# Will this change to a Trainium2 kernel pass its check?

The kernel runs 3 model parts in a row (aimv2, helium, llama1b) on the 8 cores of one Trainium2 chip. It is written with Tile and Bass and kept as a source tree under src/, which a build step joins into one file. The check builds it, runs it in the instruction-level simulator with the race detector on, and compares the outputs with a reference. The source before the change passes.

## The change

~~~diff
--- a/src/common/arena.py
+++ b/src/common/arena.py
@@ -20,12 +20,12 @@
     rows=(0, 1, 2, 3), q=4, k=5, v=6, table=7,
     scores=(0, 1, 2, 3), weights=(4, 7), mix=(5, 6), project=(7, 1, 2, 3),
     gate=(4, 4, 6, 4), up=(5, 5, 7, 5), hidden=(0, 1), down=((6, 7), (2, 3), (2, 3), (2, 3)),
-    fold=(2, 6, 2, 2), out=(2, 3, 0, 3),
+    fold=(2, 6, 2, 0), out=(2, 3, 0, 3),
 )
 HELIUM = SimpleNamespace(
     norm=(1, 0), raw=(6, 6, 4), swapped=(7, 7, 5), scores=((6, 7), (6, 7), (4, 5)), weights=(0, 1), project=(2, 6, 7),
 )
-LLAMA1B = SimpleNamespace(chain=3, qkv=2, past=2, values=2, keys=(4, 5))
+LLAMA1B = SimpleNamespace(chain=3, qkv=2, past=2, values=2, keys=(2, 3, 4, 5))
 class Arena:
     def __init__(self, nc, stack):
         self.nc = nc
--- a/src/helium/loads.py
+++ b/src/helium/loads.py
@@ -8,11 +8,13 @@
         src = k.ins[f"helium_w_{name}"][first : first + 1024, :].rearrange("(k p) c -> p k c", p=P)
         loads.append((w, w[:, :, c : c + n], src))
     return loads
-def load_angles(k, b, after):
+def load_angles(k, b):
     loads = [(raw, raw[:], k.ins[name][:, :].rearrange("(t p) c -> p t c", p=P)) for raw, name in ((b.cosn, "helium_cos"), (b.sinn, "helium_sin"))]
-    k.stream.load("load_angles", loads, after=after)
+    k.stream.load("load_angles", loads)
 def load_front(k, b, after):
-    k.stream.load("load_helium", rows(k, b, 0) + rows(k, b, 1), after=after)
+    low, high = rows(k, b, 0), rows(k, b, 1)
+    k.stream.load("load_helium", low[:1] + high, after=after)
+    k.stream.load("load_helium_kv", low[1:], queue="scalar", after=after)
 def load_back(k, b, after):
     src = k.ins["helium_w_o"][:, :].rearrange("(k p) c -> p k c", p=P)
     k.stream.load("load_helium_o", pieces(b.wo, b.wo[:], src, 8), after=after)
--- a/src/llama1b/cache.py
+++ b/src/llama1b/cache.py
@@ -19,5 +19,5 @@
     lane.over(bank, c.keysT)
 def steps(k, c):
     act, dve = (k.act, k.nc.scalar.copy), (k.dve, k.nc.vector.tensor_copy)
-    return [(turn, c, 2 * i, BANKS[i % 2], *(act, dve)[i % 2]) for i in range(4)]
+    return [(turn, c, 2 * i, BANKS[i], *(act, dve)[i % 2]) for i in range(4)]
 
--- a/src/llama1b/plan.py
+++ b/src/llama1b/plan.py
@@ -16,16 +16,14 @@
     "xs": ([P, 2, SEQS], BF16),
     "ownT": ([SEQS, QUARTERS, P], BF16),
     "mixq": ([P, QUARTERS, HEAD], BF16),
+    "trigr": ([SEQS, 2, 2, 32], F32),
 }
-FRONT = {
+TURN_A = {"turnA": ([SEQS, HEADS + 1, HEAD], F32), "vnew": ([SEQS, HEAD], BF16)}
+TURN_B = {"turnB": ([SEQS, HEADS + 1, HEAD], F32), "knew": ([P, SEQS], BF16)}
+TURNED = {"turned": ([SEQS, HEADS + 1, HEAD], BF16)}
+SPREAD = {
+    "spread": ([P, PAIRS * (ROWS + 8)], BF16),
     "trig": ([SEQS, 2, 2, 32], F32),
-    "trigr": ([SEQS, 2, 2, 32], F32),
-    "turnA": ([SEQS, HEADS + 1, HEAD], F32),
-    "turnB": ([SEQS, HEADS + 1, HEAD], F32),
-    "turned": ([SEQS, HEADS + 1, HEAD], BF16),
-    "spread": ([P, PAIRS * (ROWS + 8)], BF16),
-    "knew": ([P, SEQS], BF16),
-    "vnew": ([SEQS, HEAD], BF16),
 }
 TAIL = {
     "sq": ([P, KT, SEQS], BF16),
@@ -47,9 +45,12 @@
         self.at = {}
         self.lay(CACHE, arena.ENTRY, arena.ENTRY_END)
         self.lay(FRONT_A, arena.TWIN2, arena.TWIN2_END)
-        self.lay(FRONT_B, arena.WEIGHTS1, arena.WEIGHTS1 + 6 * arena.K)
+        self.lay(SPREAD, self.lay(FRONT_B, arena.WEIGHTS1, arena.WEIGHTS1 + 4 * arena.K), arena.WEIGHTS1 + 6 * arena.K)
         self.lay(BACK, arena.RECEIVE, arena.RECEIVE + 8 * arena.K)
         self.lay(EARLY, work_at, arena.WORK2_END)
-        self.lay(FRONT, arena.HIDDEN1, arena.HIDDEN1_END)
+        rows = arena.HIDDEN1
+        self.lay(TURN_A, rows, rows + 1408)
+        self.lay(TURN_B, rows + 2 * 1408, rows + 3 * 1408)
+        self.lay(TURNED, rows + 4 * 1408, rows + 4 * 1408 + 704)
         self.lay(TAIL, self.receive(RECEIVE, receive_at, arena.RECEIVE_END), arena.SLAB)
 
--- a/src/llama1b/scores.py
+++ b/src/llama1b/scores.py
@@ -42,7 +42,7 @@
         nc.tensor.matmul(new[0:ROWS, 0:SEQS], c.spread[:, j * ROWS : (j + 1) * ROWS], c.knew[:], start=j == 0, stop=False)
     c.at["scored new"] = pe.add(nc.tensor.matmul(new[0:ROWS, 0:SEQS], ident[0:ROWS, 0:ROWS], k.consts.own_key[:], start=False, stop=True))
     pe.over(c.spread, c.knew, c.keysT, past, new)
-def weights(k, c):
+def exponents(k, c):
     nc, act, dve = k.nc, k.act, k.dve
     past, new = k.bank[PASTS], k.bank[NEW]
     dve.wait(c.at["scored"])
@@ -54,9 +54,11 @@
     act.wait(n)
     act.add(softmax.exponents(nc, c.weights[:, 0:PAST], past[0:ROWS, :], c.nmax[:, 2:3], c.rsum[:, 0:1]))
     n = act.add(softmax.exponents(nc, c.weights[:, PAST:], new[0:ROWS, 0:SEQS], c.nmax[:, 2:3], c.rsum[:, 1:2]))
-    k.give(n, PASTS, NEW)
+    c.at["powered"] = k.give(n, PASTS, NEW)
     act.over(past, new, c.nmax)
-    dve.wait(n)
+def divide(k, c):
+    nc, dve = k.nc, k.dve
+    dve.wait(c.at["powered"])
     n = dve.add(nc.vector.tensor_tensor(c.rsum[:, 2:3], c.rsum[:, 0:1], c.rsum[:, 1:2], ALU.add))
     dve.wait(n)
     c.at["weighed"] = softmax.divide(k, c.weights[:], c.rsum[:, 2:3], c.rinv[:])
--- a/src/schedule.py
+++ b/src/schedule.py
@@ -45,11 +45,11 @@
     return [
         (a_loads.load_entry, a),
         (consts.first,), CUT,
-        (a_loads.load_index,), (a_loads.load_mlp, a),
+        (a_loads.load_index,), (a_loads.load_mlp, a), (h_loads.load_angles, b),
         (warm, 7, 4), (turn, a, 0), (copy, a, 0, dve), (squares, a, 0), (warm, 7, 3), CUT,
         (gains.turn, 7, 1), CUT,
         (turn, a, 1), (copy, a, 1, dve), (squares, a, 1), (turn, a, 2), (copy, a, 2, dve), (squares, a, 2),
-        (turn, a, 3), (copy, a, 3, dve), (squares, a, 3), (warm, 7, 1), (a_norm.roots, a),
+        (turn, a, 3), (copy, a, 3, dve), (squares, a, 3), (warm, 7, 1), (a_norm.roots, a), (l_loads.load_cache, c, "k", [0], []),
         (a_loads.load_own, a),
         (consts.rest,), (h_weights.constants, b), CUT,
     ]
@@ -74,7 +74,7 @@
         (project, a, 1), (send_x1, a, 1), gain(dve, a.wg, range(3)), (mix, a, 0),
         (project, a, 2), (send_x1, a, 2), (send_mix, a, 0), gain(dve, a.wg, range(3, 8)), gain(act, a.wu, range(2)),
         (project, a, 3), (send_x1, a, 3), gain(dve, a.wu, range(4, 8)), gain(act, a.wu, range(2, 4)), (warm, 4, 6),
-        (sq, a, 1, dve), (h_loads.load_angles, b, [a.x1R[1]]), (h_loads.load_front, b, [a.x1R[1]]),
+        (sq, a, 1, dve), (h_loads.load_front, b, [a.x1R[1]]),
         (up, a, 1, 0), (sums, a, 1), (roots, a, 1), (up, a, 1, 1), (activate, a, 1),
         (up, a, 2, 0), (sq, a, 2, dve), (turn, a, 1), (h_weights.twice, b), (sums, a, 2), (roots, a, 2), (warm, 2, 1),
         (down, a, 1, dve, act), (send_down, a, 1),
@@ -91,26 +91,28 @@
     swap, values, table, rotate, own = h_qkv.swap, h_qkv.values, h_norm.table, h_qkv.rotate, h_project.own_columns
     mix = lambda t: [(h_att.mix, b, t, 0), (h_att.mix, b, t, 1), (h_att.send, b, t)]
     return [
-        (sq, a, b, 0, act), (h_loads.load_back, b, [a.zR[0]]), (l_loads.load_queries, c, [a.zR[0]]), (l_loads.load_cache, c, "k", [0], [a.zR[0]]),
+        (sq, a, b, 0, act), (h_loads.load_back, b, [a.zR[0]]), (l_loads.load_queries, c, [a.zR[0]]),
         (products, a, b, 0, 0), (sums, b, 0), (roots, b, 0), (products, a, b, 0, 1), (rounded, b, 0), (values, b, 0), (swap, b, 0), (table, b, 0),
         (turn, a, 3), (rotate, b, 0), (own, a, b, 0), (warm, 4, 3),
         (scores, b, 0, 0), (scores, b, 0, 1), (fold, a, 2), (send_z, a, 2), (warm, 4, 3), (divide, b, 0, 0), (weights, b, 0, 0, dve), (warm, 4, 1),
         (divide, b, 0, 1), (weights, b, 0, 1, dve), (warm, 4, 1), *mix(0),
-        (down, a, 3, dve, act), (send_down, a, 3), (a_up.squares, a, 0, act), (up, a, 0, 0), (a_up.sums, a, 0), (a_up.roots, a, 0), (a_fold.rows, a, 1),
+        (down, a, 3, dve, act), (send_down, a, 3), (a_up.squares, a, 0, act), (up, a, 0, 0), (a_fold.rows, a, 1),
         (sq, a, b, 1, dve), (products, a, b, 1, 0), (sums, b, 1), (roots, b, 1), (products, a, b, 1, 1), (rounded, b, 1), (values, b, 1),
+        (a_up.sums, a, 0), (a_up.roots, a, 0),
         (h_project.run, b, 0), (l_loads.load_front, c, [b.mixR[0]]), (l_loads.load_cache, c, "k", [1], [b.mixR[0]]),
-        (swap, b, 1), (l_enter.pick, b, c), (l_enter.send, c), (table, b, 1), (rotate, b, 1), (own, a, b, 1), (fold, a, 3), (send_z, a, 3),
-        (up, a, 0, 1), (a_up.activate, a, 0), keys[0], (scores, b, 1, 0), (scores, b, 1, 1), (a_fold.rows, a, 2), (a_fold.rows, a, 3),
-        (turn, a, 0), (divide, b, 1, 0), (divide, b, 1, 1), keys[1], (warm, 3, 2),
+        (swap, b, 1), (l_enter.pick, b, c), (l_enter.send, c), (table, b, 1), (rotate, b, 1), (own, a, b, 1),
+        (scores, b, 1, 0), (scores, b, 1, 1), keys[0], (fold, a, 3), (send_z, a, 3), keys[1], (up, a, 0, 1), (a_fold.rows, a, 2),
         (l_enter.gain, c), (l_loads.load_cache, c, "v", [0, 1], [c.xR]), (l_loads.load_back, c, [c.xR]),
-        (l_qkv.products, c, 0), (l_enter.sums, c), (l_enter.roots, c), (l_qkv.tables, c), (l_qkv.scale_tables, c), (l_qkv.products, c, 1),
-        (l_qkv.rotate, c), (weights, b, 1, 0, act), (weights, b, 1, 1, act), keys[2], keys[3], *mix(1), (outputs.send_first, a, b), (outputs.store_first, a, b),
-        (l_scores.spread, c), (warm, 2, 2), (l_scores.scores, c), (sq, a, b, 2, dve), (l_scores.weights, c),
-        (products, a, b, 2, 0), (sums, b, 2), (products, a, b, 2, 1), (rounded, b, 2), (l_mix.turn, c), (roots, b, 2), (values, b, 2), (swap, b, 2),
-        (l_mix.values, c), (table, b, 2), (rotate, b, 2), (own, a, b, 2), (warm, 6, 1), (l_mix.lift, c), (l_mix.send, c),
+        (divide, b, 1, 0), (divide, b, 1, 1), (l_qkv.products, c, 0), (l_enter.sums, c), (l_enter.roots, c), (a_up.activate, a, 0),
+        (l_qkv.tables, c), (l_qkv.scale_tables, c), (l_qkv.products, c, 1),
+        (l_qkv.rotate, c), (weights, b, 1, 0, act), (weights, b, 1, 1, act), keys[2], keys[3],
+        (l_scores.spread, c), *mix(1), (outputs.send_first, a, b), (turn, a, 0), (a_fold.rows, a, 3), (l_scores.scores, c), (sq, a, b, 2, dve),
+        (l_scores.exponents, c), (products, a, b, 2, 0), (sums, b, 2), (roots, b, 2), (products, a, b, 2, 1), (l_scores.divide, c), (rounded, b, 2),
+        (l_mix.turn, c), (table, b, 2), (swap, b, 2), (values, b, 2),
+        (l_mix.values, c), (rotate, b, 2), (own, a, b, 2), (warm, 6, 2), (l_mix.lift, c), (l_mix.send, c),
         (scores, b, 2, 0), (scores, b, 2, 1), (down, a, 0, dve, act), (send_down, a, 0), (divide, b, 2, 0), (divide, b, 2, 1),
-        (weights, b, 2, 0, dve), (weights, b, 2, 1, act), *mix(2), (l_project.run, b, c), (h_project.run, b, 1), (fold, a, 0), (a_fold.rows, a, 0),
-        (warm, 3, 6), (h_project.run, b, 2),
+        (weights, b, 2, 0, dve), (weights, b, 2, 1, act), *mix(2), (outputs.store_first, a, b), (l_project.run, b, c), (h_project.run, b, 1), (fold, a, 0),
+        (a_fold.rows, a, 0), (warm, 3, 2), (h_project.run, b, 2),
         (outputs.send_last, a, b, c), (outputs.store_last, a, b, c),
     ]
 
~~~

## Review

The change moves loads, reorders the schedule, and relays tiles in src/llama1b/plan.py. Which tiles does the llama1b plan lay in each range before the change?

~~~text
$ cat -n src/llama1b/plan.py | sed -n '1,54p'
1	from src.common import arena
2	from src.common.places import Places, per
3	from src.common.types import BF16, CORES, F32, P
4	from src.llama1b.config import HEAD, HEADS, KT, OUT, PAIRS, PAST, QUARTERS, ROWS, SEQS, TILES
5	CACHE = {
6	    **per(2, "kc", [P, SEQS // 2, TILES, HEAD], BF16),
7	    "vc": ([P, SEQS, TILES, HEAD], BF16),
8	    "keysT": ([P, PAIRS, PAST], BF16),
9	}
10	FRONT_A = {"wq": ([P, KT, HEADS * HEAD], BF16)}
11	FRONT_B = {"wkv": ([P, CORES, 2, 2, HEAD], BF16)}
12	BACK = {"wo": ([P, KT, OUT], BF16)}
13	EARLY = {
14	    "cosn": ([SEQS, 32], BF16),
15	    "sinn": ([SEQS, 32], BF16),
16	    "xs": ([P, 2, SEQS], BF16),
17	    "ownT": ([SEQS, QUARTERS, P], BF16),
18	    "mixq": ([P, QUARTERS, HEAD], BF16),
19	}
20	FRONT = {
21	    "trig": ([SEQS, 2, 2, 32], F32),
22	    "trigr": ([SEQS, 2, 2, 32], F32),
23	    "turnA": ([SEQS, HEADS + 1, HEAD], F32),
24	    "turnB": ([SEQS, HEADS + 1, HEAD], F32),
25	    "turned": ([SEQS, HEADS + 1, HEAD], BF16),
26	    "spread": ([P, PAIRS * (ROWS + 8)], BF16),
27	    "knew": ([P, SEQS], BF16),
28	    "vnew": ([SEQS, HEAD], BF16),
29	}
30	TAIL = {
31	    "sq": ([P, KT, SEQS], BF16),
32	    "xg": ([P, KT, SEQS], BF16),
33	    "weights": ([ROWS, PAST + SEQS], BF16),
34	    "weightsT": ([P, TILES, ROWS], BF16),
35	    "mixs": ([P, 2, SEQS], BF16),
36	    "ys": ([SEQS, OUT], BF16),
37	    "mean": ([SEQS, 1], F32),
38	    "r": ([SEQS, 1], F32),
39	    "nmax": ([ROWS, 3], F32),
40	    "rsum": ([ROWS, 3], F32),
41	    "rinv": ([ROWS, 1], F32),
42	}
43	RECEIVE = {"xR": ([P, CORES, 2, SEQS], BF16), "mixR": ([P, CORES, 2, SEQS], BF16), "yN": ([SEQS, CORES, OUT], BF16)}
44	class Plan(Places):
45	    def __init__(self, arena_, work_at, receive_at):
46	        super().__init__(arena_, "l_")
47	        self.at = {}
48	        self.lay(CACHE, arena.ENTRY, arena.ENTRY_END)
49	        self.lay(FRONT_A, arena.TWIN2, arena.TWIN2_END)
50	        self.lay(FRONT_B, arena.WEIGHTS1, arena.WEIGHTS1 + 6 * arena.K)
51	        self.lay(BACK, arena.RECEIVE, arena.RECEIVE + 8 * arena.K)
52	        self.lay(EARLY, work_at, arena.WORK2_END)
53	        self.lay(FRONT, arena.HIDDEN1, arena.HIDDEN1_END)
54	        self.lay(TAIL, self.receive(RECEIVE, receive_at, arena.RECEIVE_END), arena.SLAB)
~~~

The old plan lays CACHE, kc0 first, from ENTRY. Where does the aimv2 plan lay its tiles, and may they lie in the same bytes?

~~~text
$ cat -n src/aimv2/plan.py | sed -n '1,71p'
1	from src.aimv2.config import HIDDEN, KT, PARTS, STEP, TILES, TOKENS
2	from src.common import arena
3	from src.common.places import Places, per
4	from src.common.types import BF16, CORES, F32, P
5	ENTRY = {
6	    **per(TILES, "x", [P, KT * P], BF16),
7	    **per(2, "junk", [P, KT * P], BF16),
8	    "diag": ([P, 2, TILES, P], BF16),
9	    "table": ([P, TOKENS], F32),
10	}
11	TURNED = {"hT": ([P, KT, TOKENS], BF16)}
12	SQUARES = per(TILES, "sq", [P, KT, P], BF16)
13	WEIGHTS = {
14	    **per(PARTS, "w1", [P, 2, STEP, P], BF16),
15	    "w1v": ([P, KT, P], BF16),
16	    "wo": ([P, KT, P], BF16),
17	    "wg": ([P, KT, HIDDEN], BF16),
18	    "wu": ([P, KT, HIDDEN], BF16),
19	    "wd": ([P, 3, KT * P], BF16),
20	}
21	SOFTMAX = {**per(TILES, "P", [P, TOKENS], BF16), **per(TILES, "PT", [P, TILES, P], BF16)}
22	HEADS = {
23	    "qT": ([P, TOKENS], BF16),
24	    "kT": ([P, TOKENS], BF16),
25	    "v": ([P, TILES, P], BF16),
26	}
27	ROWS = {
28	    **per(2, "tanh", [P, HIDDEN], F32),
29	    **per(2, "gate", [P, HIDDEN], F32),
30	    **per(2, "hid", [P, HIDDEN], BF16),
31	}
32	WORK = {
33	    "xs": ([P, TILES, P], BF16),
34	    **per(TILES, "mixs", [P, P], BF16),
35	    **per(TILES, "x1f", [P, P], F32),
36	    **per(TILES, "x1s", [P, P], BF16),
37	    **per(TILES, "ys", [P, P], BF16),
38	    **per(TILES, "yn", [P, P], BF16),
39	    "ssq": ([P, TILES], F32),
40	    "r": ([P, TILES], F32),
41	    "high": ([P, TILES], BF16),
42	    "low": ([P, TILES], F32),
43	    **per(TILES, "nmax", [P, 1], F32),
44	    **per(TILES, "rsum", [P, 1], F32),
45	    **per(TILES, "rinv", [P, 1], F32),
46	    **per(TILES, "mean", [P, 1], F32),
47	    **per(TILES, "rh", [P, 1], F32),
48	    **per(TILES, "c", [P, 1], F32),
49	}
50	DOWN = {**per(TILES, "dns", [P, KT, P], BF16), **per(TILES, "hidT", [P, 3, P], BF16)}
51	RECEIVE = {
52	    **per(TILES, "mixR", [P, CORES, P], BF16),
53	    **per(TILES, "x1R", [P, CORES, P], BF16),
54	    **per(TILES, "dnR", [P, CORES, P], BF16),
55	    **per(TILES - 1, "zR", [P, CORES, P], BF16),
56	    **per(TILES, "yN", [P, CORES, P], BF16),
57	}
58	class Plan(Places):
59	    def __init__(self, arena_):
60	        super().__init__(arena_, "a_")
61	        self.at = {}
62	        self.lay(ENTRY, arena.ENTRY, arena.ENTRY_KEYS)
63	        self.lay(TURNED, arena.ENTRY_KEYS, arena.ENTRY_END)
64	        self.lay(SQUARES, arena.ENTRY_KEYS, arena.ENTRY_END)
65	        self.lay(WEIGHTS, arena.WEIGHTS1, arena.WEIGHTS1_END)
66	        self.lay(SOFTMAX, arena.SOFTMAX1, arena.HEADS1)
67	        self.lay(HEADS, arena.HEADS1, arena.HIDDEN1)
68	        self.lay(ROWS, arena.HIDDEN1, arena.HIDDEN1_END)
69	        self.lay(WORK, arena.HIDDEN1_END, arena.DOWN1)
70	        self.lay(DOWN, arena.DOWN1, arena.WORK1_END)
71	        self.receive_end = self.receive(RECEIVE, arena.RECEIVE, arena.RECEIVE_END)
~~~

The schedule is reordered in several places by the change. What is the whole old order, and which parts call the names the change moves?

~~~text
$ cat -n src/schedule.py | sed -n '36,115p'
36	        c = l_plan.Plan(k.arena, b.work_end, b.receive_end)
37	        k.gains = gains.Gains(k.arena, k.consts.end, arena.CONSTS_END)
38	        with exchange.opened(tc, a.received + b.received + c.received, 32) as k.exchange, tc.manual_schedule():
39	            play(k, "enter", enter(k, a, b, c))
40	            play(k, "aimv2", aimv2(k, a, b, c))
41	            play(k, "helium", helium(k, a, b, c))
42	def enter(k, a, b, c):
43	    dve = k.dve
44	    turn, copy, squares = a_norm.turn, a_norm.copy, a_norm.squares
45	    return [
46	        (a_loads.load_entry, a),
47	        (consts.first,), CUT,
48	        (a_loads.load_index,), (a_loads.load_mlp, a),
49	        (warm, 7, 4), (turn, a, 0), (copy, a, 0, dve), (squares, a, 0), (warm, 7, 3), CUT,
50	        (gains.turn, 7, 1), CUT,
51	        (turn, a, 1), (copy, a, 1, dve), (squares, a, 1), (turn, a, 2), (copy, a, 2, dve), (squares, a, 2),
52	        (turn, a, 3), (copy, a, 3, dve), (squares, a, 3), (warm, 7, 1), (a_norm.roots, a),
53	        (a_loads.load_own, a),
54	        (consts.rest,), (h_weights.constants, b), CUT,
55	    ]
56	def aimv2(k, a, b, c):
57	    act, dve = k.act, k.dve
58	    scores, exponents, weights, copy, mix, send_mix = a_att.scores, a_att.exponents, a_att.weights, a_att.copy, a_att.mix, a_att.send
59	    project, send_x1 = a_project.run, a_project.send
60	    gain = lambda lane, w, tiles: (a_up.gains, a, lane, w, tiles)
61	    scale = lambda lane, half, tiles: (h_weights.scale, b, lane, half, tiles)
62	    sq, up, sums, roots = a_up.squares, a_up.products, a_up.sums, a_up.roots
63	    activate, turn, down, send_down = a_up.activate, a_up.turn, a_down.run, a_down.send
64	    queries, keys, values = a_qkv.copy_queries, a_qkv.copy_keys, a_qkv.copy_values
65	    return [
66	        (a_qkv.gains_qk, a), (a_qkv.gains_v, a), (a_norm.diagonals, a), (a_qkv.products_qk, a),
67	        (a_qkv.products_v, a, range(6)), (queries, a, 1, 1), (keys, a), (queries, a, 2, 2),
68	        (scores, a, 1), (a_qkv.products_v, a, (6, 7)), (scores, a, 2), (scores, a, 3), (exponents, a, 1), (values, a),
69	        (queries, a, 0, 1), (scores, a, 0), (exponents, a, 2),
70	        (warm, 4, 2), (weights, a, 1), (exponents, a, 3), (warm, 5, 2), (copy, a, 1, dve), (mix, a, 1), (send_mix, a, 1),
71	        (weights, a, 2), (warm, 6, 1), (copy, a, 2, act), (exponents, a, 0), (mix, a, 2), (send_mix, a, 2),
72	        (weights, a, 3), (warm, 5, 2), (copy, a, 3, dve), (mix, a, 3), (send_mix, a, 3),
73	        (gains.turn, 4, 2), (weights, a, 0), (warm, 6, 1), (copy, a, 0, act), (warm, 4, 3),
74	        (project, a, 1), (send_x1, a, 1), gain(dve, a.wg, range(3)), (mix, a, 0),
75	        (project, a, 2), (send_x1, a, 2), (send_mix, a, 0), gain(dve, a.wg, range(3, 8)), gain(act, a.wu, range(2)),
76	        (project, a, 3), (send_x1, a, 3), gain(dve, a.wu, range(4, 8)), gain(act, a.wu, range(2, 4)), (warm, 4, 6),
77	        (sq, a, 1, dve), (h_loads.load_angles, b, [a.x1R[1]]), (h_loads.load_front, b, [a.x1R[1]]),
78	        (up, a, 1, 0), (sums, a, 1), (roots, a, 1), (up, a, 1, 1), (activate, a, 1),
79	        (up, a, 2, 0), (sq, a, 2, dve), (turn, a, 1), (h_weights.twice, b), (sums, a, 2), (roots, a, 2), (warm, 2, 1),
80	        (down, a, 1, dve, act), (send_down, a, 1),
81	        (up, a, 2, 1), scale(dve, 0, range(5)), (activate, a, 2), (sq, a, 3, act), (up, a, 3, 0), scale(dve, 0, (5, 6, 7)),
82	        (sums, a, 3), (roots, a, 3), (turn, a, 2), scale(act, 1, (0,)), (project, a, 0), scale(dve, 1, (5, 6, 7)), (warm, 2, 3),
83	        (a_fold.run, a, 1), (a_fold.send, a, 1), (send_x1, a, 0), scale(act, 1, (1, 2, 3)), (down, a, 2, act, act), (send_down, a, 2), scale(act, 1, (4,)),
84	        (h_weights.add_up, b, (0, 1, 2, 3, 5, 6, 7, 4)), (up, a, 3, 1), (h_weights.angles, b, (7, 6)), (activate, a, 3), (warm, 7, 1),
85	    ]
86	def helium(k, a, b, c):
87	    act, dve = k.act, k.dve
88	    scores, divide, weights, keys = h_att.scores, h_att.divide, h_att.weights, l_cache.steps(k, c)
89	    up, turn, down, send_down, fold, send_z = a_up.products, a_up.turn, a_down.run, a_down.send, a_fold.run, a_fold.send
90	    sq, products, sums, roots, rounded = h_norm.squares, h_qkv.products, h_norm.sums, h_norm.roots, h_qkv.rounded
91	    swap, values, table, rotate, own = h_qkv.swap, h_qkv.values, h_norm.table, h_qkv.rotate, h_project.own_columns
92	    mix = lambda t: [(h_att.mix, b, t, 0), (h_att.mix, b, t, 1), (h_att.send, b, t)]
93	    return [
94	        (sq, a, b, 0, act), (h_loads.load_back, b, [a.zR[0]]), (l_loads.load_queries, c, [a.zR[0]]), (l_loads.load_cache, c, "k", [0], [a.zR[0]]),
95	        (products, a, b, 0, 0), (sums, b, 0), (roots, b, 0), (products, a, b, 0, 1), (rounded, b, 0), (values, b, 0), (swap, b, 0), (table, b, 0),
96	        (turn, a, 3), (rotate, b, 0), (own, a, b, 0), (warm, 4, 3),
97	        (scores, b, 0, 0), (scores, b, 0, 1), (fold, a, 2), (send_z, a, 2), (warm, 4, 3), (divide, b, 0, 0), (weights, b, 0, 0, dve), (warm, 4, 1),
98	        (divide, b, 0, 1), (weights, b, 0, 1, dve), (warm, 4, 1), *mix(0),
99	        (down, a, 3, dve, act), (send_down, a, 3), (a_up.squares, a, 0, act), (up, a, 0, 0), (a_up.sums, a, 0), (a_up.roots, a, 0), (a_fold.rows, a, 1),
100	        (sq, a, b, 1, dve), (products, a, b, 1, 0), (sums, b, 1), (roots, b, 1), (products, a, b, 1, 1), (rounded, b, 1), (values, b, 1),
101	        (h_project.run, b, 0), (l_loads.load_front, c, [b.mixR[0]]), (l_loads.load_cache, c, "k", [1], [b.mixR[0]]),
102	        (swap, b, 1), (l_enter.pick, b, c), (l_enter.send, c), (table, b, 1), (rotate, b, 1), (own, a, b, 1), (fold, a, 3), (send_z, a, 3),
103	        (up, a, 0, 1), (a_up.activate, a, 0), keys[0], (scores, b, 1, 0), (scores, b, 1, 1), (a_fold.rows, a, 2), (a_fold.rows, a, 3),
104	        (turn, a, 0), (divide, b, 1, 0), (divide, b, 1, 1), keys[1], (warm, 3, 2),
105	        (l_enter.gain, c), (l_loads.load_cache, c, "v", [0, 1], [c.xR]), (l_loads.load_back, c, [c.xR]),
106	        (l_qkv.products, c, 0), (l_enter.sums, c), (l_enter.roots, c), (l_qkv.tables, c), (l_qkv.scale_tables, c), (l_qkv.products, c, 1),
107	        (l_qkv.rotate, c), (weights, b, 1, 0, act), (weights, b, 1, 1, act), keys[2], keys[3], *mix(1), (outputs.send_first, a, b), (outputs.store_first, a, b),
108	        (l_scores.spread, c), (warm, 2, 2), (l_scores.scores, c), (sq, a, b, 2, dve), (l_scores.weights, c),
109	        (products, a, b, 2, 0), (sums, b, 2), (products, a, b, 2, 1), (rounded, b, 2), (l_mix.turn, c), (roots, b, 2), (values, b, 2), (swap, b, 2),
110	        (l_mix.values, c), (table, b, 2), (rotate, b, 2), (own, a, b, 2), (warm, 6, 1), (l_mix.lift, c), (l_mix.send, c),
111	        (scores, b, 2, 0), (scores, b, 2, 1), (down, a, 0, dve, act), (send_down, a, 0), (divide, b, 2, 0), (divide, b, 2, 1),
112	        (weights, b, 2, 0, dve), (weights, b, 2, 1, act), *mix(2), (l_project.run, b, c), (h_project.run, b, 1), (fold, a, 0), (a_fold.rows, a, 0),
113	        (warm, 3, 6), (h_project.run, b, 2),
114	        (outputs.send_last, a, b, c), (outputs.store_last, a, b, c),
115	    ]
~~~

The schedule places a load of the llama1b cache kc0 in the entry part with an empty after list, while aimv2 x tiles share ENTRY. What does stream.load wait for and on which queue does it issue?

~~~text
$ cat -n src/common/stream.py | sed -n '1,27p'
1	RING = 12
2	WINDOW = 0
3	class Stream:
4	    def __init__(self, tc):
5	        self.tc, self.nc = tc, tc.nc
6	        self.ring = [tc.alloc_semaphore(f"load{i}") for i in range(RING)]
7	        self.total = [0] * RING
8	        self.next = 0
9	    def load(self, name, loads, queue="sync", after=()):
10	        done, count, engine, window = {}, {}, getattr(self.nc, queue), WINDOW
11	        with self.tc.tile_critical(name=name, done=done):
12	            if after:
13	                engine.keepalive_nop([engine.lower_ap(t[:]) for t in after])
14	                done[self.ring[self.next % RING], 16] = [t[:] for t in after]
15	            listed = {(self.next + j) % RING for j in range(len(loads))}
16	            for tensor, dst, src in loads:
17	                i, behind = self.next % RING, (self.next - window) % RING
18	                if window:
19	                    engine.wait_ge(self.ring[behind], count.get(behind, 0 if behind in listed else self.total[behind]))
20	                self.next += 1
21	                count[i] = count.get(i, 0) + 16
22	                self.total[i] += 16
23	                engine.dma_start(dst, src).then_inc(self.ring[i], 16)
24	                done.setdefault((self.ring[i], count[i]), []).append(tensor[:])
25	def pieces(tensor, dst, src, step):
26	    n = dst.shape[1]
27	    return [(tensor, dst[:, i : min(i + step, n)], src[:, i : min(i + step, n)]) for i in range(0, n, step)]
~~~

The schedule turns x tiles by a_norm.turn, copy and squares before the moved kc0 load. Which engines read x0 to x3?

~~~text
$ cat -n src/aimv2/norm.py | sed -n '1,54p'
1	from src.aimv2.config import EPS, KT, PARTS, SCALE, STEP, TILES, TOKENS, WIDTH
2	from src.common import norms
3	from src.common.arena import AIMV2, wide
4	from src.common.types import ALU, P
5	def turn(k, p, t):
6	    bank = k.bank[AIMV2.rows[t]]
7	    out = wide(bank)[:].rearrange("p (k c) -> p k c", k=KT)
8	    rows = p.x[t][:].rearrange("t (a p b) -> t a b p", a=PARTS, b=STEP)
9	    for i in range(KT):
10	        inst = k.nc.tensor.transpose(out[:, i, :], rows[:, i // STEP, i % STEP, :], k.consts.ident[:])
11	    p.at["turned", t] = k.pe.add(inst)
12	    k.pe.over(p.x[t], bank)
13	def copy(k, p, t, lane):
14	    bank = k.bank[AIMV2.rows[t]]
15	    out = wide(bank)[:].rearrange("p (k c) -> p k c", k=KT)
16	    lane.wait(p.at["turned", t])
17	    dst = p.hT[:, :, t * P : (t + 1) * P]
18	    inst = k.nc.scalar.copy(dst, out) if lane is k.act else k.nc.vector.tensor_copy(dst, out)
19	    p.at["copied", t] = lane.add(inst)
20	    lane.over(bank, p.hT)
21	def squares(k, p, t):
22	    junk = p.junk[t % 2]
23	    k.act.wait(p.at.get(("squared", t - 2)))
24	    p.at["squared", t] = k.act.add(norms.square_rows(k.nc, junk[:], p.ssq[:, t : t + 1], p.x[t][:], WIDTH))
25	    k.act.over(p.x[t], junk, p.ssq)
26	def roots(k, p):
27	    k.pool.wait(*(p.at["squared", t] for t in range(TILES)))
28	    n = k.pool.add(norms.add_eps(k.nc.gpsimd, p.ssq[:], p.ssq[:], EPS))
29	    k.pool.wait(n)
30	    k.pool.add(norms.inverse_root(k, p.r[:], p.ssq[:]))
31	    k.pool.over(p.ssq, p.r)
32	def diagonals(k, p):
33	    nc, dve, ident = k.nc, k.dve, k.consts.ident[:]
34	    n = dve.add(nc.vector.tensor_scalar(p.high[:], p.r[:], SCALE**0.5, None, ALU.mult))
35	    for t in range(TILES):
36	        inst = nc.vector.tensor_scalar(p.diag[:, 0, t, :], ident, p.r[:, t : t + 1], SCALE**0.5, ALU.mult, ALU.mult)
37	        p.at["spread", 0] = dve.add(inst)
38	    dve.wait(n)
39	    n = dve.add(nc.vector.scalar_tensor_tensor(p.low[:], p.r[:], SCALE**0.5, p.high[:], ALU.mult, ALU.subtract))
40	    dve.wait(n)
41	    for t in range(TILES):
42	        p.at["spread", 1] = dve.add(nc.vector.tensor_scalar(p.diag[:, 1, t, :], ident, p.low[:, t : t + 1], None, ALU.mult))
43	    dve.over(p.r, p.high, p.low, p.diag)
44	def table(k, p, number):
45	    bank = k.bank[number]
46	    k.take(k.pe, number)
47	    for i in range(2):
48	        k.pe.wait(p.at["spread", i])
49	        diag = p.diag[:, i, :, :].rearrange("p t c -> p (t c)")
50	        n = k.pe.add(k.nc.tensor.matmul(bank[:], k.consts.ones[:], diag, start=i == 0, stop=i == 1))
51	    k.pe.over(p.diag)
52	    k.act.wait(n)
53	    p.at["tabled"] = k.give(k.act.add(k.nc.scalar.copy(p.table[:], bank[:, 0:TOKENS])), number)
54	    k.act.over(bank, p.table)
~~~

Stream.load opens its own tile_critical, skips the keepalive for an empty after, and hands its semaphores to done. How does play split steps into sections, and where do load steps fall?

~~~text
$ cat -n src/common/play.py | sed -n '1,21p'
1	CUT = "cut"
2	OUTSIDE = ("send", "store", "load")
3	def play(k, name, steps):
4	    inside, count = [], 0
5	    def flush():
6	        nonlocal count
7	        if inside:
8	            with k.section(f"{name}{count}"):
9	                for fn, *args in inside:
10	                    fn(k, *args)
11	            inside.clear()
12	            count += 1
13	    for step in steps:
14	        if step == CUT:
15	            flush()
16	        elif step[0].__name__.split("__")[-1].startswith(OUTSIDE):
17	            flush()
18	            step[0](k, *step[1:])
19	        else:
20	            inside.append(step)
21	    flush()
~~~

play flushes a section at each step whose function name starts with send, store or load. In the helium order the change moves the fold rows of tile 3 from ahead of send_first to behind it, and store_first, which already followed send_first, further back. What do send_first, store_first and send_last read and need?

~~~text
$ cat -n src/outputs.py | sed -n '1,22p'
1	from src.common.types import P
2	def rows(a, t):
3	    return a.yN[t], lambda r: a.yN[t][:, r, :], a.yn[t][:]
4	def block(b, t):
5	    return b.yN[t], lambda r: b.yN[t][:, r, :], b.ys[t][:]
6	def y0(k, a, t):
7	    return k.outs[0][t * P : (t + 1) * P, :].rearrange("p (r c) -> p r c", c=P), a.yN[t][:]
8	def y1(k, b, t):
9	    return k.outs[1][t * P : (t + 1) * P, :], b.yN[t][:]
10	def send_first(k, a, b):
11	    k.exchange.collect([rows(a, 1), rows(a, 2), rows(a, 3), block(b, 0)])
12	def store_first(k, a, b):
13	    k.exchange.store([y0(k, a, 1), y0(k, a, 2), y0(k, a, 3), y1(k, b, 0)])
14	def send_last(k, a, b, c):
15	    k.exchange.gather(c.yN[:], c.ys[:], "R b c -> S b R c")
16	    k.exchange.collect([rows(a, 0), block(b, 1), block(b, 2)])
17	    k.exchange.close()
18	def store_last(k, a, b, c):
19	    sp = k.nc.sync
20	    early = a.mixR + a.x1R + a.dnR + a.zR + a.yN[1:] + b.mixR + b.yN[:1] + [c.xR, c.mixR, *c.kc, c.vc, c.wo, c.wq, c.wkv, b.wo]
21	    sp.keepalive_nop([sp.lower_ap(t[:]) for t in early])
22	    k.exchange.store([y0(k, a, 0), y1(k, b, 1), (k.outs[2][:, :], c.yN[:]), y1(k, b, 2)])
~~~

Lines 10 and 11 showed that send_first collects a.yn of tiles 1, 2 and 3, and the changed schedule lists a_fold.rows of tile 3 after send_first. Does a_fold.rows write a.yn, and which banks and marks does it use?

~~~text
$ cat -n src/aimv2/fold.py | sed -n '1,25p'
1	from src.common import matmul
2	from src.common.arena import AIMV2, wide
3	from src.common.types import ALU, CORES, P
4	def run(k, p, t):
5	    nc, number, bank = k.nc, AIMV2.fold[t], k.bank[AIMV2.fold[t]]
6	    out = bank[:, 0:P]
7	    k.take(k.pe, number)
8	    n = k.pe.add(matmul.accumulate(nc, out, [(k.consts.ident[:], p.dnR[t][:, r, :]) for r in range(CORES)]))
9	    k.pe.over(p.dnR[t])
10	    k.dve.wait(n)
11	    p.at["folded", t] = n = k.dve.add(nc.vector.tensor_tensor(p.ys[t][:], out, p.x1f[t][:], ALU.add))
12	    k.give(n, number)
13	    k.dve.over(bank, p.x1f[t], p.ys[t])
14	def send(k, p, t):
15	    k.exchange.gather(p.zR[t - 1][:], p.ys[t][:], "R p c -> S p R c")
16	def rows(k, p, t):
17	    nc, number, bank = k.nc, AIMV2.out[t], k.bank[AIMV2.out[t]]
18	    out = wide(bank)[:, 0:P]
19	    k.take(k.pe, number)
20	    k.pe.wait(p.at["folded", t])
21	    n = k.pe.add(nc.tensor.transpose(out, p.ys[t][:], k.consts.ident[:]))
22	    k.pe.over(p.ys[t])
23	    k.act.wait(n)
24	    k.give(k.act.add(nc.scalar.copy(p.yn[t][:], out)), number)
25	    k.act.over(bank, p.yn[t])
~~~

Lines 21 to 25 of src/aimv2/fold.py showed that rows writes yn of tile t on the scalar engine, so send_first now stands ahead of the write of yn[3]. How does the exchange collect, store and signal, which tensors does it name, and would it notice a source tile that is written only after it?

~~~text
$ cat -n src/common/exchange.py | sed -n '1,48p'
1	from contextlib import contextmanager
2	from concourse import mybir
3	from concourse.libnrt import ArmIdentity
4	from concourse.replica_groups import get_dma_mask_from_physical
5	from src.common.types import CORES, EVERYONE
6	NODE = 128
7	class Exchange:
8	    def __init__(self, tc, handle):
9	        self.tc, self.cc = tc, handle
10	        self.free = list(handle.sems)
11	        self.sent, self.count, self.sources = self.free.pop(0), 0, []
12	        self.where = {arm.logical: arm.pa for arm in (ArmIdentity(i, n=NODE) for i in range(NODE))}
13	        masks = [get_dma_mask_from_physical(self.where[r].phys, self.where[0].phys) for r in range(CORES)]
14	        self.arrivals = sum(bin(mask).count("1") for mask in masks)
15	    def broadcast(self, received, sent, **pattern):
16	        sem = self.free.pop(0)
17	        inc = self.cc.remote_dma_broadcast_einops(received, sent, remote_sem=sem, local_sem=self.sent, **pattern)
18	        self.count += self.tc.nc.gpsimd.remote_dma_broadcast_local_sem_inc
19	        self.sources.append(sent)
20	        self.cc.wait_inc(sem, inc, acquire=[received])
21	    def gather(self, received, sent, pattern):
22	        self.broadcast(received, sent, repeat=pattern)
23	    def scatter(self, received, sent, pattern):
24	        self.broadcast(received, sent, rearrange=pattern)
25	    def close(self):
26	        self.cc.wait_inc(self.sent, self.count, acquire_for_writing=self.sources, block_collective=True)
27	    def arms(self, engine):
28	        for arm in self.tc.SwitchCoreId([engine], n=NODE):
29	            rank = arm.logical % CORES
30	            yield arm, rank, self.where[arm.logical - rank]
31	    def collect(self, moves):
32	        sems = [self.free.pop(0) for _ in moves]
33	        for arm, rank, root in self.arms(mybir.EngineType.Pool):
34	            mask = get_dma_mask_from_physical(arm.pa.phys, root.phys)
35	            for sem, (_, slot, sent) in zip(sems, moves):
36	                self.cc.remote_dma(slot(rank), sent, remote_sem=sem, pid=root.pnc, routing_id=root.rid, dma_engine_mask=mask)
37	            if rank == 0:
38	                for sem, (buffer, _, _) in zip(sems, moves):
39	                    self.cc.wait_inc(sem, self.arrivals, acquire=[buffer[:]])
40	    def store(self, pairs):
41	        for _, rank, _ in self.arms(mybir.EngineType.SP):
42	            if rank == 0:
43	                for dst, src in pairs:
44	                    self.tc.nc.sync.dma_start(dst, src)
45	@contextmanager
46	def opened(tc, buffers, count):
47	    with tc.collective(replica_groups=EVERYONE, shared_outs=[b[:] for b in buffers], sems=count) as handle:
48	        yield Exchange(tc, handle)
~~~

Line 36 of src/common/exchange.py sends yn[3] by remote_dma without a local semaphore. Which lines of the library's tile.py state the source rule for a plain remote_dma?

~~~text
$ grep -rnE 'remote_dma|acquire_for_writing|local_sem|never written|uninit' lib/concourse/tile.py
(library or docs, not printed)
~~~

That grep pointed to lines 624 to 660 of lib/concourse/tile.py for how a sender's source is released without a local semaphore. For the later write of yn[3] in src/aimv2/fold.py, does Tile order it behind the send, refuse it, or leave it unordered?

~~~text
$ cat -n lib/concourse/tile.py | sed -n '606,662p'
(library or docs, not printed)
~~~

Those lines showed that a send without a local semaphore gets a Tile completion semaphore, so the later write of yn[3] is ordered behind the send and not racing it. How does the simulator treat a DMA read of SBUF bytes that nothing has written: do any .pyi stubs or simulator modules name an uninitialized read error?

~~~text
$ grep -rnE 'require_finite|[Uu]ninit[a-z_]*[ _](read|byte|mem|data|sbuf|psum|SBUF|PSUM|input|element)|detect_uninit|read of (memory|bytes)' lib/concourse
(library or docs, not printed)
~~~

The last grep showed a check_uninitialized_reads option that is on by default, in bass_interp_rust.pyi line 453, so the early send of yn[3] likely stops as a bad read. Does the check stop at the early send of yn[3], as the order of send_first and fold rows suggests?

## Verdict

1. The change moves loads, relays llama1b tiles, changes banks and reorders the helium schedule.
2. Deciding hazard: send_first (src/outputs.py line 11) collects rows(a, 3), which is a.yn[3] by line 3. The writer is a_fold.rows (src/aimv2/fold.py line 24). The old schedule lists rows of tile 3 on line 103, ahead of send_first on line 107. The new one lists send_first, then turn of tile 0, then rows of tile 3. play.py flushes before a send, so the send is traced first and no wait can lead it behind the write. Line 36 of src/common/exchange.py sends without a local semaphore; Tile holds the later write until the send is done, so it is likely no race. The simulator checks uninitialized reads by default, so yn[3] is likely reported as a bad read.
3. kc0 loaded in entry: it lies at the start of ENTRY, as the x tiles do; the turns and squares listed ahead read them in earlier sections, so Tile orders the load. Later readers of x were not searched.
4. Helium bank takes, fold bank 0 and the scalar-queue load were not fully read. They stay open and are weighed less.

Forecast: bad read.

## The check

~~~text
tile_stack_aimv2_helium_llama1b.py: 45 modules, 1640 lines
E   concourse.bass_interp.WorkerFailure: Worker process crashed during simulation: 1 (exit code 1), 2 (exit code 1), 3 (exit code 1), 4 (exit code 1), 5 (exit code 1), 7 (exit code 1)
E   Worker 1 raised RuntimeError: Attempt to read data for sbuf tensor timed_kernel/a_yn3_164 (id: 77) accessed memory that's uninitialized [len(self.mem_ids) = 244]
E   caused by RuntimeError: in instruction I-1971: OpDebugInfo(OpDebugInfoData { op_name: None, tensorizer_id: None, filename: Some("tile_stack_aimv2_helium_llama1b.py"), lineno: Some(891), bass_funcname: Some("common_exchange__Exchange.collect"), kernel_name: Some("test_tile_stack_aimv2_helium_llama1b:timed_kernel"), 
E   (The other workers' errors are in this exception's `raised`, and on stderr.)
1 failed
~~~

## Finding the cause

The check answered the question: a bad read of a_yn3 in Exchange.collect, as lines 10 and 11 of src/outputs.py suggested. Which exact lines of the changed schedule hold send_first, rows of tile 3 and the steps around them, for a patch that moves one line?

~~~text
$ cat -n src/schedule.py | sed -n '93,117p'
93	    return [
94	        (sq, a, b, 0, act), (h_loads.load_back, b, [a.zR[0]]), (l_loads.load_queries, c, [a.zR[0]]),
95	        (products, a, b, 0, 0), (sums, b, 0), (roots, b, 0), (products, a, b, 0, 1), (rounded, b, 0), (values, b, 0), (swap, b, 0), (table, b, 0),
96	        (turn, a, 3), (rotate, b, 0), (own, a, b, 0), (warm, 4, 3),
97	        (scores, b, 0, 0), (scores, b, 0, 1), (fold, a, 2), (send_z, a, 2), (warm, 4, 3), (divide, b, 0, 0), (weights, b, 0, 0, dve), (warm, 4, 1),
98	        (divide, b, 0, 1), (weights, b, 0, 1, dve), (warm, 4, 1), *mix(0),
99	        (down, a, 3, dve, act), (send_down, a, 3), (a_up.squares, a, 0, act), (up, a, 0, 0), (a_fold.rows, a, 1),
100	        (sq, a, b, 1, dve), (products, a, b, 1, 0), (sums, b, 1), (roots, b, 1), (products, a, b, 1, 1), (rounded, b, 1), (values, b, 1),
101	        (a_up.sums, a, 0), (a_up.roots, a, 0),
102	        (h_project.run, b, 0), (l_loads.load_front, c, [b.mixR[0]]), (l_loads.load_cache, c, "k", [1], [b.mixR[0]]),
103	        (swap, b, 1), (l_enter.pick, b, c), (l_enter.send, c), (table, b, 1), (rotate, b, 1), (own, a, b, 1),
104	        (scores, b, 1, 0), (scores, b, 1, 1), keys[0], (fold, a, 3), (send_z, a, 3), keys[1], (up, a, 0, 1), (a_fold.rows, a, 2),
105	        (l_enter.gain, c), (l_loads.load_cache, c, "v", [0, 1], [c.xR]), (l_loads.load_back, c, [c.xR]),
106	        (divide, b, 1, 0), (divide, b, 1, 1), (l_qkv.products, c, 0), (l_enter.sums, c), (l_enter.roots, c), (a_up.activate, a, 0),
107	        (l_qkv.tables, c), (l_qkv.scale_tables, c), (l_qkv.products, c, 1),
108	        (l_qkv.rotate, c), (weights, b, 1, 0, act), (weights, b, 1, 1, act), keys[2], keys[3],
109	        (l_scores.spread, c), *mix(1), (outputs.send_first, a, b), (turn, a, 0), (a_fold.rows, a, 3), (l_scores.scores, c), (sq, a, b, 2, dve),
110	        (l_scores.exponents, c), (products, a, b, 2, 0), (sums, b, 2), (roots, b, 2), (products, a, b, 2, 1), (l_scores.divide, c), (rounded, b, 2),
111	        (l_mix.turn, c), (table, b, 2), (swap, b, 2), (values, b, 2),
112	        (l_mix.values, c), (rotate, b, 2), (own, a, b, 2), (warm, 6, 2), (l_mix.lift, c), (l_mix.send, c),
113	        (scores, b, 2, 0), (scores, b, 2, 1), (down, a, 0, dve, act), (send_down, a, 0), (divide, b, 2, 0), (divide, b, 2, 1),
114	        (weights, b, 2, 0, dve), (weights, b, 2, 1, act), *mix(2), (outputs.store_first, a, b), (l_project.run, b, c), (h_project.run, b, 1), (fold, a, 0),
115	        (a_fold.rows, a, 0), (warm, 3, 2), (h_project.run, b, 2),
116	        (outputs.send_last, a, b, c), (outputs.store_last, a, b, c),
117	    ]
~~~

The helium bank takes and the aimv2 turn order were left open. Which banks do helium steps take and give?

~~~text
$ grep -rnE '(take|give|wait_for)\(|turn_of\(t\):|def turn_of|turn_of =' src/helium
src/helium/norm.py:8:    k.take(lane, ("sq", t % 2))
src/helium/norm.py:13:    k.give(n, ("sq", t % 2))
src/helium/norm.py:24:    k.take(k.pe, number)
src/helium/project.py:11:    k.take(k.pe, number)
src/helium/project.py:19:    b.at["projected", t] = k.give(k.act.add(nc.scalar.copy(b.ys[t][:], out)), number)
src/helium/attention.py:10:    k.take(k.pe, number)
src/helium/attention.py:15:    k.take(k.act, ("P", slot(t, h)))
src/helium/attention.py:25:    k.give(n, ("P", s))
src/helium/attention.py:26:    k.take(lane, ("PT", s))
src/helium/attention.py:32:    k.give(n, ("PT", s))
src/helium/attention.py:34:    k.give(k.act.add(k.nc.scalar.copy(b.mixs[t][:, h, :], bank[:, 0:P])), number)
src/helium/weights.py:5:    k.take(lane, "gains2")
src/helium/weights.py:31:        k.take(k.pe, number)
src/helium/weights.py:39:        k.give(n, number, "angles")
src/helium/qkv.py:14:        k.take(k.pe, number)
src/helium/qkv.py:24:    k.take(k.act, ("qkb", t % 2))
src/helium/qkv.py:30:    k.take(k.pe, number)
src/helium/qkv.py:33:    b.at["swapped", t] = k.give(n, ("qkb", t % 2))
src/helium/qkv.py:44:    k.take(dve, "turned", "angles")
src/helium/qkv.py:47:    k.give(n, RAW[t])
src/helium/qkv.py:51:    k.give(n, SWAPPED[t])
src/helium/qkv.py:59:    b.at["rotated", t] = k.give(n, "turned", number)
~~~

Line 109 of the changed src/schedule.py shows send_first ahead of turn of tile 0 and rows of tile 3, and the build reached the run, so the bank order held. Does the kernel pass once send_first follows rows of tile 3?

The message names a read of uninitialized SBUF tensor a_yn3 in Exchange.collect. Line 109 of the changed src/schedule.py lists send_first ahead of a_fold.rows of tile 3. Lines 10 and 11 of src/outputs.py show that send_first collects a.yn[3], and line 24 of src/aimv2/fold.py shows that rows copies the transposed ys into yn[3] on the scalar engine. Because play.py flushes the open section and runs each send step at its place in the list, Tile traces the send as the earlier access and holds the later write behind it. No wait leads the write to the send. The change set this off by moving rows of tile 3 from the line with rows of tile 2 to a place behind send_first.

~~~diff
--- a/src/schedule.py
+++ b/src/schedule.py
@@ -106,7 +106,7 @@
         (divide, b, 1, 0), (divide, b, 1, 1), (l_qkv.products, c, 0), (l_enter.sums, c), (l_enter.roots, c), (a_up.activate, a, 0),
         (l_qkv.tables, c), (l_qkv.scale_tables, c), (l_qkv.products, c, 1),
         (l_qkv.rotate, c), (weights, b, 1, 0, act), (weights, b, 1, 1, act), keys[2], keys[3],
-        (l_scores.spread, c), *mix(1), (outputs.send_first, a, b), (turn, a, 0), (a_fold.rows, a, 3), (l_scores.scores, c), (sq, a, b, 2, dve),
+        (l_scores.spread, c), *mix(1), (turn, a, 0), (a_fold.rows, a, 3), (outputs.send_first, a, b), (l_scores.scores, c), (sq, a, b, 2, dve),
         (l_scores.exponents, c), (products, a, b, 2, 0), (sums, b, 2), (roots, b, 2), (products, a, b, 2, 1), (l_scores.divide, c), (rounded, b, 2),
         (l_mix.turn, c), (table, b, 2), (swap, b, 2), (values, b, 2),
         (l_mix.values, c), (rotate, b, 2), (own, a, b, 2), (warm, 6, 2), (l_mix.lift, c), (l_mix.send, c),
~~~

The send of yn[3] should find the bytes that rows wrote, so the bad read likely goes away. The run likely passes, since the build accepted the bank order; a remaining fault would likely lie in the reuse of hand-placed memory inside a helium section.

~~~text
tile_stack_aimv2_helium_llama1b.py: 45 modules, 1640 lines
Relative error of output 0 in the simulator: 3.684e-03
Relative error of output 1 in the simulator: 6.046e-03
Relative error of output 2 in the simulator: 7.651e-03
1 passed
~~~

## Why

The changed src/schedule.py listed outputs.send_first ahead of a_fold.rows for tile 3. In src/outputs.py, send_first collects, among others, a.yn[3]; in src/aimv2/fold.py, rows copies the transposed ys of its tile into yn on the scalar engine. src/common/play.py runs a send step at its place in the list, so the send of yn[3] came before its write. The run stopped in Exchange.collect, with a_yn3 reported as uninitialized. A patch that only moved send_first behind the turn of tile 0 and the rows of tile 3 passed; it passed both steps at once, but the message names a_yn3, which rows writes.

In these runs, send_first failed when listed ahead of the rows step of tile 3, and held when listed behind it.

Read before the verdict: src/llama1b/plan.py:1-54, src/aimv2/plan.py:1-71, src/schedule.py:36-115, src/common/stream.py:1-27, src/aimv2/norm.py:1-54, src/common/play.py:1-21, src/outputs.py:1-22, src/aimv2/fold.py:1-25, src/common/exchange.py:1-48, lib/concourse/tile.py:606-662.
